# Will this change to a Trainium2 kernel pass its check?

The kernel runs 3 model parts in a row (w2v, aftf, olmo1) on the 8 cores of one Trainium2 chip. It is written with Tile and Bass and kept as a source tree under src/, which a build step joins into one file. The check builds it, runs it in the instruction-level simulator with the race detector on, and compares the outputs with a reference. The source before the change passes.

## The change

~~~diff
--- a/src/aftf/own.py
+++ b/src/aftf/own.py
@@ -16,21 +16,21 @@
         self.z, self.h = space.tile(wide, F32, "aftf_z"), space.tile(wide, BF16, "aftf_h2")
         env.nc.gpsimd.tensor_tensor(self.res[:], x, env.cols["aftf_b_o"].unsqueeze(2).broadcast_to(wide), ALU.add)
         cols = env.cols
-        self.norm = FeatureNorm(env, space, 4, self.z[:], self.zb, EPS, "aftf_fn2", cols["aftf_g_m"])
+        self.norm = FeatureNorm(env, space, 4, self.zb[:], self.zb, EPS, "aftf_fn2", cols["aftf_g_m"])
     def project(self):
-        nc = self.env.nc
-        acc = Accumulators(self.env, (3,), OWN, "aftf_o_ps")
-        first = project(self.env, acc, lambda k: self.w_o[k // 4].view[:, k % 4, :], lambda k: self.own[:, k, :])
-        acc.drain(lambda ps, m: nc.vector.tensor_tensor(self.z[:, m, :], ps, self.res[:, m, :], ALU.add))
-        nc.scalar.copy(self.zb[:], self.z[:])
+        self.acc = Accumulators(self.env, (3,), OWN, "aftf_o_ps")
+        first = project(self.env, self.acc, lambda k: self.w_o[k // 4].view[:, k % 4, :], lambda k: self.own[:, k, :])
+        self._add(self.zb)
         for block in self.w_o:
             block.done()
         return first
+    def _add(self, out):
+        self.acc.drain(lambda ps, m: self.env.nc.vector.tensor_tensor(out[:, m, :], ps, self.res[:, m, :], ALU.add))
     def second_norm(self):
         cols, wide = self.env.cols, [P, KT, OWN]
         load = tables.switch(self.env, tables.LOGEXP)
         self.norm.mean()
-        self.norm.variance(load, then=tables.GELU)
+        self.norm.variance(load, then=tables.GELU, beside=lambda: self._add(self.z))
         self.norm.finish(self.h)
         self.env.nc.gpsimd.tensor_tensor(self.z[:], self.z[:], cols["aftf_b_mdown"].unsqueeze(2).broadcast_to(wide), ALU.add)
 
--- a/src/common/mlp.py
+++ b/src/common/mlp.py
@@ -35,13 +35,13 @@
         (j, i), counter = divmod(t, TILES), self.act_count
         up = self.weights[j][0]
         self.touched += [up, self.h, ps]
-        self.gelus += [ps, hid, self.b_up[0]]
+        self.gelus += [ps, hid, self.b_up]
         wait(nc.tensor, counter, self.gelu_at.get(t - len(self.ups)))
         for k in range(KT):
             w = up[:].rearrange("p (k n) -> p k n", k=KT)[:, k, i * P : (i + 1) * P]
             last = nc.tensor.matmul(ps[:], w, self.act(k), start=k == 0, stop=k == KT - 1)
         wait(nc.scalar, self.pe, self.pe.up(last))
-        self.gelu_at[t] = counter.up(nc.scalar.activation(hid[:], ps[:], ACT.Gelu_apprx_tanh, bias=self.b_up[1][:, t : t + 1]))
+        self.gelu_at[t] = counter.up(nc.scalar.activation(hid[:], ps[:], ACT.Gelu_apprx_tanh, bias=self.b_up[:, t : t + 1]))
     def _down(self, done, t):
         nc, hid, (j, i) = self.env.nc, self.hids[t % len(self.hids)], divmod(t, TILES)
         down = self.weights[j][1]
--- a/src/common/norm.py
+++ b/src/common/norm.py
@@ -60,9 +60,11 @@
         if load is not None:
             keep_behind(self.env, first, load)
         return tables.switch(self.env, then, behind=last) if then else None
-    def variance(self, load=None, then=None):
+    def variance(self, load=None, then=None, beside=None):
         self.spread()
         self.gained()
+        if beside is not None:
+            beside()
         return self.root(load, then)
     def finish(self, out):
         nc, row = self.env.nc, self.rstd[:].unsqueeze(1).broadcast_to([P, KT // len(self.parts), self.n])
--- a/src/olmo1/finish.py
+++ b/src/olmo1/finish.py
@@ -4,8 +4,9 @@
     env.links.scatter([(land, rows[:])], "R t (S c) -> S (R t) c", behind)
     res = space.tile([P, ROW_TILES, OUT], BF16, "olmo_res")
     return res, env.nc.sync.dma_start(res[:], land[0:TOKENS, :].rearrange("(t p) c -> p t c", p=P))
-def send_share(env, land, part, t, behind):
-    env.links.scatter([(land.share[t][:], part[:])], "R p (S c) -> S p R c", behind)
+def send_share(env, land, part, t, behind, half=None):
+    cols = slice(0, OUT) if half is None else slice(half * OUT // 2, (half + 1) * OUT // 2)
+    env.links.scatter([(land.share[t][:, :, cols], part[:])], "R p (S c) -> S p R c", behind)
 def add_shares(env, land, res, t):
     nc = env.nc
     ps = env.arena.bank(4 + t, [P, OUT], F32, "share_ps")
--- a/src/olmo1/glu.py
+++ b/src/olmo1/glu.py
@@ -1,4 +1,4 @@
-from src.common.base import ACT, ALU, BANK, BF16, F32, KT, P
+from src.common.base import ACT, ALU, BANK, BF16, CORES, F32, KT, P
 from src.common.section import free, section, wait
 from src.olmo1.config import BLOCK, HID_TILES, SENDERS, TOKENS, WIDTH
 TILES = BLOCK // P
@@ -56,29 +56,34 @@
 class Down:
     def __init__(self, env, blocks, hid):
         self.env, self.blocks, self.hid = env, blocks, hid
+    @staticmethod
+    def _chunk(x, c):
+        return x.rearrange("p (s c t) -> p s c t", s=CORES, t=BANK // CORES)[:, :, c, :]
     def _products(self, t, c, ps):
-        rows, cols = slice(t * P, (t + 1) * P), slice(c * BANK, (c + 1) * BANK)
+        rows = slice(t * P, (t + 1) * P)
         def product(i):
-            w = self.blocks[i // 2].view[:, i % 2, cols]
+            w = self._chunk(self.blocks[i // 2].view[:, i % 2, :], c)
             return self.env.nc.tensor.matmul(ps[:], self.hid[:, i, rows], w, start=i == 0, stop=i == HID_TILES - 1)
         return [product(i) for i in range(HID_TILES)]
+    def _keep(self, copy, part, c, ps):
+        return copy(self._chunk(part[:], c), ps[:].rearrange("p (s t) -> p s t", s=CORES))
     def _banks(self, t):
         return [self.env.arena.bank(4 * (1 - t) + c, [P, BANK], F32, "down_ps") for c in range(WIDTH // BANK)]
     def first(self, part):
         nc, starts = self.env.nc, []
         for c, ps in enumerate(self._banks(0)):
             starts.append(self._products(0, c, ps)[-1])
-            copy = nc.vector.tensor_copy if c % 2 else nc.scalar.copy
-            copy(part[:, c * BANK : (c + 1) * BANK], ps[:])
+            self._keep(nc.vector.tensor_copy if c % 2 else nc.scalar.copy, part, c, ps)
         return starts[0]
-    def second(self, part):
-        env, nc, banks = self.env, self.env.nc, self._banks(1)
+    def second(self, part, half):
+        env, nc, chunks = self.env, self.env.nc, range(2 * half, 2 * half + 2)
+        banks = [self._banks(1)[c] for c in chunks]
         pe, act, dve = (env.counters[n] for n in ("pe", "act", "dve"))
         with section(env, "down", pe, act, dve) as done:
-            for c, ps in enumerate(banks):
+            for c, ps in zip(chunks, banks):
                 engine, copy, counter = (nc.vector, nc.vector.tensor_copy, dve) if c % 2 else (nc.scalar, nc.scalar.copy, act)
                 wait(engine, pe, pe.up(self._products(1, c, ps)[-1]))
-                counter.up(copy(part[:, c * BANK : (c + 1) * BANK], ps[:]))
+                counter.up(self._keep(copy, part, c % 2, ps))
             free(done, pe, [self.hid, *banks, *(b.slot for b in self.blocks)])
             free(done, act, [part, *banks[0::2]])
             free(done, dve, [part, *banks[1::2]])
--- a/src/olmo1/plan.py
+++ b/src/olmo1/plan.py
@@ -27,14 +27,16 @@
     def first_half(self):
         self.products.rest(range(2, HID_TILES // 2))
         self.hid = self.products.rest(range(HID_TILES // 2, HID_TILES))
-        self.parts = [self.space.tile([P, WIDTH], BF16, f"part{t}") for t in range(ROW_TILES)]
+        self.parts = [self.space.tile([P, WIDTH], BF16, "part0")]
         self.down = glu.Down(self.env, self.weights.down, self.hid)
         return self.down.first(self.parts[0])
     def second_half(self, lands):
         env = self.env
         finish.send_share(env, lands, self.parts[0], 0, self.arrived)
-        self.down.second(self.parts[1])
-        finish.send_share(env, lands, self.parts[1], 1, self.arrived)
+        halves = [self.space.tile([P, WIDTH // 2], BF16, f"part1_{i}") for i in range(2)]
+        for i, part in enumerate(halves):
+            self.down.second(part, i)
+            finish.send_share(env, lands, part, 1, self.arrived, i)
         for t in range(ROW_TILES):
             if t:
                 warm(env, 6, 2.5)
--- a/src/schedule.py
+++ b/src/schedule.py
@@ -34,18 +34,18 @@
             w2v.project(lands)
             w2v.mlp(lands, aftf.prepare)
             aftf.enter(w2v.next_tokens(), w2v.space.over(), lands.h1, w2v)
-            w2v.fill(6)
+            w2v.fill(9)
             fold = olmo1.start_fold()
             fold.step(1)
             odd_sent = w2v.send_next(y0, aftf.keys())
             aftf.mix(lands.mix1, w2v.fill)
             env.links.arrive(odd_sent, [y0])
-            w2v.fill(5)
+            w2v.fill(7)
             fold.step(2)
             aftf.project(lands.mix1)
-        with session(env, SecondLands(env, y0), 13) as lands:
+        with session(env, SecondLands(env, y0), 14) as lands:
             aftf.second_norm(lands.h2)
-            w2v.fill(10)
+            w2v.fill(9)
             y1, summed = aftf.mlp(lands.share, fold, lambda: w2v.finish(lands.rest_share))
             olmo1.weights.load_last(env, summed)
             olmo1.enter(y1, lands.unit)
--- a/src/w2v/own.py
+++ b/src/w2v/own.py
@@ -1,10 +1,11 @@
 import concourse.bass as bass
 from src.common.base import ALU, BF16, D, F32, KT, P
-from src.common.norm import FeatureNorm
+from src.common.mlp import TILES
+from src.common.norm import FeatureNorm, bias_through
 from src.common.order import wait_for
 from src.common.project import Accumulators, project
 from src.common.rows import from_rows
-from src.w2v.config import EPS, EVEN, HEAD_ROWS, ODD, OWN, TAIL
+from src.w2v.config import EPS, EVEN, HEAD_ROWS, HID, ODD, OWN, TAIL
 def load_rows(env, space):
     queue, x, n = env.nc.sync, env.ins["w2v_x"], EVEN + ODD
     pid = queue.partition_id()
@@ -28,16 +29,26 @@
         self.env, self.w_o, self.mix, self.z, self.res = env, w_o, mix, z[:, :, cols], res[:, :, cols]
         self.cols, self.acc = cols, Accumulators(env, banks, n, f"{name}_o_ps")
         self.zb = space.tile([P, KT, n], BF16, f"{name}_zb")
-        gain, bias = env.cols["w2v_g_m"], env.cols["w2v_b_m"]
-        self.norm = FeatureNorm(env, space, stat, self.z, self.zb, EPS, name, gain, bias, kept)
+        self.norm = FeatureNorm(env, space, stat, self.zb[:], self.zb, EPS, name, env.cols["w2v_g_m"], kept=kept)
     def project(self, ms=range(KT)):
         return project(self.env, self.acc, lambda k: self.w_o[k // 4].view[:, k % 4, :], lambda k: self.mix[:, k, self.cols], ms)
-    def add(self):
-        nc = self.env.nc
-        self.acc.drain(lambda ps, m: nc.vector.tensor_tensor(self.z[:, m, :], ps, self.res[:, m, :], ALU.add))
-        nc.scalar.copy(self.zb[:], self.z)
+    def add(self, out):
+        self.acc.drain(lambda ps, m: self.env.nc.vector.tensor_tensor(out[:, m, :], ps, self.res[:, m, :], ALU.add))
+    def mean(self):
+        self.add(self.zb)
+        self.norm.mean()
+    def keep(self):
+        self.norm.gained()
+        self.add(self.z)
     def finish(self, h):
         return self.norm.finish(h)
+def up_bias(env, weights):
+    shift, out = env.hold.tile([P, KT], BF16, "w2v_shift_m"), env.hold.tile([P, HID // P], F32, "w2v_up_bias")
+    env.nc.vector.tensor_copy(shift[:], env.cols["w2v_b_m"])
+    views = [up[:].rearrange("p (k n) -> p k n", k=KT) for up, _ in weights]
+    tile = lambda i, k: views[i // TILES][:, k, i % TILES * P : (i % TILES + 1) * P]
+    bias_through(env, 4, tile, shift, env.cols["w2v_b_up"], out[:], "w2v_up_bias")
+    return out
 def add_bias(env, z, behind):
     bias = env.cols["w2v_b_down"]
     wait_for(env, env.nc.gpsimd.tensor_tensor(z[:], z[:], bias.unsqueeze(2).broadcast_to([P, KT, OWN]), ALU.add), behind)
--- a/src/w2v/plan.py
+++ b/src/w2v/plan.py
@@ -32,32 +32,32 @@
         assert scratch.at - env.arena.base["work"] == W2V_BYTES
         res = own.residual(env, scratch, *self.rows)
         ahead = own.Part(env, w_o, lands.mix, res, self.z, NEXT, (0,), 3, scratch, None, "w2v_next")
-        behind = own.Part(env, w_o, lands.mix, res, self.z, REST, (1, 2), 1, scratch, self.side.over(), "w2v_rest")
-        warm(env, 5, 3.0)
+        behind = own.Part(env, w_o, lands.mix, res, self.z, REST, (1, 2), 5, scratch, self.side.over(), "w2v_rest")
+        self.b_up = own.up_bias(env, self.weights.mlp)
+        warm(env, 5, 1.0)
         ahead.project()
-        ahead.add()
         behind.project(range(0, KT // 2))
-        ahead.norm.mean()
+        ahead.mean()
         behind.project(range(KT // 2, KT))
         for block in w_o:
             block.done()
-        ahead.norm.variance()
+        ahead.norm.spread()
+        ahead.keep()
+        ahead.norm.root()
         ahead.finish(self.h_next[:])
         env.links.quad_gather(lands.next[:], self.h_next[:].rearrange("p k t -> p (k t)"))
-        behind.add()
-        warm(env, 4, 2.0)
-        behind.norm.mean()
+        warm(env, 4, 1.5)
+        behind.mean()
         env.stream.more(3, behind.norm.spread())
-        behind.norm.gained()
+        behind.keep()
         behind.norm.root(then=tables.GELU)
         normed = behind.finish(self.h_rest[:])
         env.links.quad_gather(lands.rest[:], self.h_rest[:].rearrange("p k t -> p (k t)"))
         own.add_bias(env, self.z, normed)
         self.thirds, self.land = list(range(THIRDS)), lands.rest
     def _pass(self, land, cols, acc, banks, space, name):
-        act, b_up = land[:].rearrange("p q (k t) -> p q k t", k=KT), (self.env.cols.tiles["w2v"], self.env.cols["w2v_b_up"])
-        n = QUAD * (cols.stop - cols.start)
-        return Pass(self.env, self.weights.mlp, land, lambda k: act[:, :, k, cols], n, b_up, acc, banks, space, name)
+        act, n = land[:].rearrange("p q (k t) -> p q k t", k=KT), QUAD * (cols.stop - cols.start)
+        return Pass(self.env, self.weights.mlp, land, lambda k: act[:, :, k, cols], n, self.b_up, acc, banks, space, name)
     def mlp(self, lands, beside):
         env, nc = self.env, self.env.nc
         acc = Accumulators(env, (4, 5, 6, 7), QUAD * ODD, "w2v_acc")
~~~

## Review

The change touches norm sources, PSUM banks, scatter halves, a session count of 14 and bias tiles. The first question is what FeatureNorm in src/common/norm.py does with its source, its bias and the functions spread, gained, root, and what bias_through in the same file is.

~~~text
$ cat -n src/common/norm.py | sed -n '1,80p'
1	from src.common import tables
2	from src.common.base import ACT, ALU, BF16, D, F32, KT, P
3	from src.common.order import keep_behind
4	def inverse_std(env, out, var, eps):
5	    first = env.nc.scalar.activation(out, var, ACT.Ln, bias=env.consts.eps[eps][: var.shape[0], :])
6	    return first, env.nc.scalar.activation(out, out, ACT.Exp, scale=-0.5)
7	class RowStats:
8	    def __init__(self, env, space, most, turns):
9	        stats, aggr = env.nc.vector.BN_STATS_DIM, env.nc.vector.BN_AGGR_DIM
10	        self.env, self.most, self.taken, self.last = env, most, [], None
11	        self.stats = space.turns(turns, [P, 2, stats], F32, "row_stats")
12	        self.mv = space.turns(turns, [P, most, aggr], F32, "row_mv")
13	        self.minus = space.turns(turns, [P, most], F32, "row_minus")
14	        self.rstd = space.turns(turns, [P, most], F32, "row_rstd")
15	    def take(self, x, name):
16	        nc, stats = self.env.nc, self.stats()
17	        if not self.taken:
18	            self.open = self.mv()
19	        for h in range(2):
20	            nc.vector.bn_stats(stats[:, h, :], x[:, h * (D // 2) : (h + 1) * (D // 2)])
21	        self.last = nc.vector.bn_aggr(self.open[:, len(self.taken), :], stats[:].rearrange("p h s -> p (h s)"))
22	        self.taken.append(name)
23	    def close(self, eps):
24	        n, mv, minus, rstd = len(self.taken), self.open, self.minus(), self.rstd()
25	        self.env.nc.vector.tensor_scalar(minus[:, :n], mv[:, :n, 0], -1.0, None, ALU.mult)
26	        inverse_std(self.env, rstd[:, :n], mv[:, :n, 1], eps)
27	        names, self.taken = self.taken, []
28	        return {t: (minus[:, i : i + 1], rstd[:, i : i + 1]) for i, t in enumerate(names)}
29	class FeatureNorm:
30	    def __init__(self, env, space, bank, z, zb, eps, name, gain=None, bias=None, kept=None):
31	        self.env, self.z, self.zb, self.eps, self.n, self.gain, self.bias = env, z, zb, eps, z.shape[2], gain, bias
32	        kept, wide = kept or space, [P, KT, self.n]
33	        parts = 2 if self.n > P else 1
34	        self.parts = [slice(i * KT // parts, (i + 1) * KT // parts) for i in range(parts)]
35	        self.c = kept.tile(wide, F32, f"{name}_centred")
36	        self.sq = space.tile(wide, BF16, f"{name}_square")
37	        self.rstd = kept.tile([P, self.n], F32, f"{name}_rstd")
38	        self.stat = lambda what: env.arena.bank(bank, [P, self.n], F32, f"{name}_{what}")
39	    def _average(self, x, what):
40	        out = self.stat(what)
41	        for k in range(KT):
42	            self.last = self.env.nc.tensor.matmul(out[:], self.env.consts.mean[:], x[:, k, :], start=k == 0, stop=k == KT - 1)
43	        return out
44	    def _columns(self, column, half):
45	        return column[:, half].unsqueeze(2).broadcast_to([P, KT // len(self.parts), self.n])
46	    def mean(self):
47	        nc, mean = self.env.nc, self._average(self.zb, "mean")
48	        row = mean[:].unsqueeze(1).broadcast_to([P, KT // len(self.parts), self.n])
49	        for half in self.parts:
50	            nc.vector.tensor_tensor(self.c[:, half, :], self.z[:, half, :], row, ALU.subtract)
51	            nc.scalar.activation(self.sq[:, half, :], self.c[:, half, :], ACT.Square)
52	    def gained(self):
53	        for half in self.parts if self.gain is not None else ():
54	            self.env.nc.vector.tensor_tensor(self.c[:, half, :], self.c[:, half, :], self._columns(self.gain, half), ALU.mult)
55	    def spread(self):
56	        self.var = self._average(self.sq, "var")
57	        return self.last
58	    def root(self, load=None, then=None):
59	        first, last = inverse_std(self.env, self.rstd[:], self.var[:], self.eps)
60	        if load is not None:
61	            keep_behind(self.env, first, load)
62	        return tables.switch(self.env, then, behind=last) if then else None
63	    def variance(self, load=None, then=None):
64	        self.spread()
65	        self.gained()
66	        return self.root(load, then)
67	    def finish(self, out):
68	        nc, row = self.env.nc, self.rstd[:].unsqueeze(1).broadcast_to([P, KT // len(self.parts), self.n])
69	        for half in self.parts:
70	            product = out if self.bias is None else self.c
71	            last = nc.vector.tensor_tensor(product[:, half, :], self.c[:, half, :], row, ALU.mult)
72	        for half in self.parts if self.bias is not None else ():
73	            last = nc.vector.tensor_tensor(out[:, half, :], self.c[:, half, :], self._columns(self.bias, half), ALU.add)
74	        return last
75	def bias_through(env, bank, weights, shift, own, out, name):
76	    tiles = out.shape[1]
77	    ps = env.arena.bank(bank, [P, tiles], F32, f"{name}_ps")
78	    for i in range(tiles):
79	        for k in range(KT):
80	            env.nc.tensor.matmul(ps[:, i : i + 1], weights(i, k), shift[:, k : k + 1], start=k == 0, stop=k == KT - 1)
~~~

norm.py showed that the mean uses zb and the centring reads z on the vector engine, and that bias_through fills a bank by matmuls in lines 75-80. The next question is how src/w2v/plan.py orders Parts, mlp passes, holds and weights.

~~~text
$ cat -n src/w2v/plan.py | sed -n '1,80p'
1	from src.common import tables
2	from src.common.base import BF16, F32, KT, P, QUAD
3	from src.common.mlp import Pass
4	from src.common.project import Accumulators
5	from src.common.warm import warm
6	from src.aftf.config import W2V_BYTES
7	from src.w2v import output, own
8	from src.w2v.attend import attend
9	from src.w2v.config import EVEN, NEXT, NEXT_BYTES_AT, ODD, OWN, REST, REST_AT, REST_END, TAIL, THIRD, THIRDS, VECTORS
10	from src.w2v.loads import Weights, loads
11	class W2v:
12	    def __init__(self, env):
13	        self.env, self.weights = env, Weights(env, env.stream.plan(loads(env.ins)))
14	        self.y = env.hold.tile([P, KT, OWN], BF16, "y0")
15	    def attend(self, land, side, more_loads):
16	        env = self.env
17	        def small_loads():
18	            env.cols.load(env, env.hold, 6, "w2v", VECTORS, env.nc.sync)
19	            more_loads()
20	            self.side = side.sub(4096)
21	            self.rows = own.load_rows(env, self.side.over())
22	        attend(env, small_loads, self.weights, land)
23	        env.cols.turn(env, "w2v")
24	    def project(self, lands):
25	        env, w_o, self.space = self.env, self.weights.w_o, self.env.arena.space("work")
26	        self.z = self.space.tile([P, KT, OWN], F32, "w2v_z")
27	        self.h_next = self.space.tile([P, KT, ODD], BF16, "w2v_h_next")
28	        self.h_rest = self.space.tile([P, KT, TAIL + EVEN], BF16, "w2v_h_rest")
29	        self.hids = self.space.sub(1024)
30	        self.rest_parts = self.space.tile([P, QUAD, THIRDS, KT, THIRD], BF16, "w2v_rest_parts")
31	        self.scratch = scratch = self.space.over()
32	        assert scratch.at - env.arena.base["work"] == W2V_BYTES
33	        res = own.residual(env, scratch, *self.rows)
34	        ahead = own.Part(env, w_o, lands.mix, res, self.z, NEXT, (0,), 3, scratch, None, "w2v_next")
35	        behind = own.Part(env, w_o, lands.mix, res, self.z, REST, (1, 2), 1, scratch, self.side.over(), "w2v_rest")
36	        warm(env, 5, 3.0)
37	        ahead.project()
38	        ahead.add()
39	        behind.project(range(0, KT // 2))
40	        ahead.norm.mean()
41	        behind.project(range(KT // 2, KT))
42	        for block in w_o:
43	            block.done()
44	        ahead.norm.variance()
45	        ahead.finish(self.h_next[:])
46	        env.links.quad_gather(lands.next[:], self.h_next[:].rearrange("p k t -> p (k t)"))
47	        behind.add()
48	        warm(env, 4, 2.0)
49	        behind.norm.mean()
50	        env.stream.more(3, behind.norm.spread())
51	        behind.norm.gained()
52	        behind.norm.root(then=tables.GELU)
53	        normed = behind.finish(self.h_rest[:])
54	        env.links.quad_gather(lands.rest[:], self.h_rest[:].rearrange("p k t -> p (k t)"))
55	        own.add_bias(env, self.z, normed)
56	        self.thirds, self.land = list(range(THIRDS)), lands.rest
57	    def _pass(self, land, cols, acc, banks, space, name):
58	        act, b_up = land[:].rearrange("p q (k t) -> p q k t", k=KT), (self.env.cols.tiles["w2v"], self.env.cols["w2v_b_up"])
59	        n = QUAD * (cols.stop - cols.start)
60	        return Pass(self.env, self.weights.mlp, land, lambda k: act[:, :, k, cols], n, b_up, acc, banks, space, name)
61	    def mlp(self, lands, beside):
62	        env, nc = self.env, self.env.nc
63	        acc = Accumulators(env, (4, 5, 6, 7), QUAD * ODD, "w2v_acc")
64	        self._pass(lands.next, slice(0, ODD), acc, (0, 3), self.scratch, "w2v_next_mlp").run()
65	        parts = self.scratch.tile([P, QUAD, KT, ODD], BF16, "w2v_next_parts")
66	        def keep(ps, m):
67	            copy = nc.vector.tensor_copy if m.start // acc.per % 2 else nc.scalar.copy
68	            copy(parts[:, :, m, :].rearrange("p q m t -> p m q t"), ps.rearrange("p m (q t) -> p m q t", q=QUAD))
69	        acc.drain(keep)
70	        env.links.quad_scatter(lands.next_share[:], parts[:].rearrange("p q m t -> p q (m t)"))
71	        beside()
72	        total = output.total(env, lands.next_share, 0, slice(0, KT * ODD))
73	        output.add_up(env, total[:].rearrange("p (m t) -> p m t", m=KT), self.z, self.y, NEXT)
74	        self._next_third()
75	    def _next_third(self):
76	        env, i = self.env, self.thirds[0]
77	        self.acc = Accumulators(env, (6, 7), QUAD * THIRD, f"w2v_acc{i}")
78	        space = env.arena.space("work", skip=self.hids.at - env.arena.base["work"], size=1024)
79	        self.rest = self._pass(self.land, slice(i * THIRD, (i + 1) * THIRD), self.acc, (0, 5), space, f"w2v_rest_mlp{i}")
80	    def fill(self, count):
~~~

This call asks in what order src/schedule.py, lines 1-59, opens its sessions and which counts it passes to them.

~~~text
$ cat -n src/schedule.py | sed -n '1,59p'
1	from contextlib import ExitStack
2	from src.aftf.plan import Aftf
3	from src.common.arena import SIDE, SLOTS, Arena
4	from src.common.base import BF16, D, ENG, P
5	from src.common.columns import Columns
6	from src.common.consts import Consts
7	from src.common.env import Env
8	from src.common.exchange import session
9	from src.common.lands import FirstLands, SecondLands
10	from src.common.section import Counter
11	from src.common.stream import SLOT, Stream
12	from src.olmo1 import config as olmo1_config
13	from src.olmo1.plan import Olmo1
14	from src.w2v.plan import W2v
15	def begin(stack, tc, ins, outs):
16	    env = Env(tc, tc.nc, ins, outs)
17	    env.arena = Arena(stack, tc)
18	    env.hold = env.arena.space("hold")
19	    stack.enter_context(tc.manual_schedule(engines={ENG.PE, ENG.SP, ENG.Activation, ENG.DVE}))
20	    env.consts, env.cols = Consts(env), Columns()
21	    env.counters = {engine: Counter(env, engine) for engine in ("pe", "act", "dve")}
22	    env.stream = Stream(env, env.arena.space("ring").turns(SLOTS, [P, SLOT], BF16, "slot"))
23	    return env
24	def run(tc, ins, outs):
25	    with ExitStack() as stack:
26	        env = begin(stack, tc, ins, outs)
27	        w2v, aftf, olmo1 = W2v(env), Aftf(env), Olmo1(env)
28	        y0 = env.nc.dram_tensor("land_y0", [1280, D], BF16)[:, :]
29	        with session(env, FirstLands(env, y0), 7) as lands:
30	            side = env.arena.space("lands", skip=SIDE)
31	            w2v.attend(lands.mix, side, lambda: aftf.small_loads(side, olmo1_config.VECTORS))
32	            env.cols.turn(env, "rest")
33	            aftf.near.exponentials()
34	            w2v.project(lands)
35	            w2v.mlp(lands, aftf.prepare)
36	            aftf.enter(w2v.next_tokens(), w2v.space.over(), lands.h1, w2v)
37	            w2v.fill(6)
38	            fold = olmo1.start_fold()
39	            fold.step(1)
40	            odd_sent = w2v.send_next(y0, aftf.keys())
41	            aftf.mix(lands.mix1, w2v.fill)
42	            env.links.arrive(odd_sent, [y0])
43	            w2v.fill(5)
44	            fold.step(2)
45	            aftf.project(lands.mix1)
46	        with session(env, SecondLands(env, y0), 13) as lands:
47	            aftf.second_norm(lands.h2)
48	            w2v.fill(10)
49	            y1, summed = aftf.mlp(lands.share, fold, lambda: w2v.finish(lands.rest_share))
50	            olmo1.weights.load_last(env, summed)
51	            olmo1.enter(y1, lands.unit)
52	            w2v.add_rest(lands.rest_share)
53	            first = olmo1.hidden(lands.unit)
54	            rest_sent = w2v.send_rest(y0, first)
55	            y1_sent = olmo1.send_rows(lands, first)
56	            env.links.store(outs[0][:, :], y0, rest_sent)
57	            env.links.store(outs[1][:, :], lands.y1, y1_sent)
58	            olmo1.first_half()
59	            olmo1.second_half(lands)
~~~

This call asks how src/common/exchange.py, lines 1-74, counts sends and arrivals, since the change splits one scatter into two.

~~~text
$ cat -n src/common/exchange.py | sed -n '1,74p'
1	from contextlib import contextmanager
2	import concourse.bass as bass
3	from src.common.base import ALL, CORES, ENG, QUAD
4	from src.common.order import wait_for
5	from src.common.routes import ARMS, ENGINES, engines_into_first, quad, route_to_first
6	class Links:
7	    def __init__(self, env, cc):
8	        self.env, self.cc, self.free = env, cc, list(cc.sems)
9	    def gather(self, pairs, pattern, behind=None):
10	        self._send(pairs, dict(repeat=pattern), behind)
11	    def gather_halves(self, lands, h, senders=CORES):
12	        flat, n = [land[:].rearrange("p r k t -> p r (k t)") for land in lands], h.shape[1] * h.shape[2] // len(lands)
13	        own = h[:].rearrange("p k t -> p (k t)")
14	        pairs = [(land, own[:, i * n : (i + 1) * n]) for i, land in enumerate(flat)]
15	        if senders == CORES:
16	            for pair in pairs:
17	                self.gather([pair], "R p f -> S p R f")
18	            return
19	        sems = [self.free.pop(0) for _ in pairs]
20	        for arm in self.env.tc.SwitchCoreId([ENG.Pool], n=ARMS):
21	            for sem, (dst, src) in zip(sems, pairs):
22	                if arm.logical % CORES < senders:
23	                    inc = self.cc.remote_dma_broadcast_einops(dst, src, remote_sem=sem, repeat="R p f -> S p R f")
24	        for sem, (dst, _) in zip(sems, pairs):
25	            self.cc.wait_inc(sem, inc * senders // CORES, acquire=[dst])
26	    def scatter(self, pairs, pattern, behind=None):
27	        self._send(pairs, dict(rearrange=pattern), behind)
28	    def _send(self, pairs, how, behind=None):
29	        sem, total = self.free.pop(0), 0
30	        for dst, src in pairs:
31	            total += self.cc.remote_dma_broadcast_einops(dst, src, remote_sem=sem, **how)
32	            wait_for(self.env, self.cc.last_trigger, behind)
33	        self.cc.wait_inc(sem, total, acquire=[dst for dst, _ in pairs])
34	    def quad_gather(self, land, src):
35	        self._quad(land, lambda me, i: (land[:, me, :], src))
36	    def quad_scatter(self, land, src):
37	        self._quad(land, lambda me, i: (land[:, me, :], src[:, i, :]))
38	    def _quad(self, land, part):
39	        sem = self.free.pop(0)
40	        for arm in self.env.tc.SwitchCoreId([ENG.Pool], n=ARMS):
41	            me, cores = quad(arm)
42	            pieces = []
43	            for i, core in enumerate(cores):
44	                (dst, src), where = part(me, i), dict(rid=core.rid, pnc=core.pnc, write_sem=sem.sem) if core is not None else {}
45	                pieces.append(([bass.Src(src)], [bass.Dst(dst, **where)]))
46	            self.cc.remote_dma_fused([bass.RemoteDMATransfer(dma_engine_mask=ENGINES, pieces=pieces)])
47	        self.cc.wait_inc(sem, ENGINES.bit_length() * (QUAD - 1), acquire=[land])
48	    def to_first(self, pairs, behind=None):
49	        env, sem = self.env, self.free.pop(0)
50	        for arm in env.tc.SwitchCoreId([ENG.Pool], n=ARMS):
51	            rank, first, mask = route_to_first(arm)
52	            for dst, src in pairs:
53	                if rank == 0 and dst(0) is not None:
54	                    wait_for(env, env.nc.gpsimd.dma_start(dst(0), src), behind)
55	                elif rank:
56	                    route = dict(pid=first.pnc, routing_id=first.rid, dma_engine_mask=mask)
57	                    wait_for(env, self.cc.remote_dma(dst(rank), src, remote_sem=sem, **route), behind)
58	        return sem, len(pairs)
59	    def arrive(self, sent, lands):
60	        sem, count = sent
61	        for arm in self.env.tc.SwitchCoreId([ENG.Pool], n=ARMS):
62	            if arm.logical % CORES == 0:
63	                self.cc.wait_inc(sem, count * engines_into_first(arm), acquire=lands)
64	    def store(self, out, land, sent):
65	        env = self.env
66	        for arm in env.tc.SwitchCoreId([ENG.Pool], n=ARMS):
67	            if arm.logical % CORES == 0:
68	                self.cc.wait_inc(sent[0], sent[1] * engines_into_first(arm), acquire=[land])
69	                env.nc.gpsimd.dma_start(out, land)
70	@contextmanager
71	def session(env, lands, sems):
72	    with env.tc.collective(replica_groups=ALL, shared_outs=lands.all(), sems=sems) as cc:
73	        env.links = Links(env, cc)
74	        yield lands
~~~

A hazard opened so far: up_bias on the tensor engine may wait for ring slots. Plan line 36 stands where up_bias is inserted, before the w_o blocks are done in lines 42-43. This call asks in which order src/w2v/loads.py plans the w_o and mlp weights, and which of them are resident.

~~~text
$ cat -n src/w2v/loads.py | sed -n '1,21p'
1	from src.common.base import BF16, KT, P
2	from src.common.mlp import BLOCK, TILES
3	from src.common.stream import SLOT, fetch, row_tiles
4	from src.w2v.config import HID
5	def loads(ins):
6	    w_o = row_tiles(ins["w2v_w_o"])
7	    return [w_o[:, 0:4, :], w_o[:, 4:8, :]]
8	class Weights:
9	    def __init__(self, env, blocks):
10	        self.env, self.w_o, n = env, blocks, HID // BLOCK
11	        space = env.arena.space("mlp")
12	        self.mlp = [[space.tile([P, SLOT], BF16, f"w2v_{side}{j}") for side in ("up", "down")] for j in range(n)]
13	        self.sems = [env.tc.alloc_semaphore(f"w2v_mlp{i}") for i in range(2 * n)]
14	    def load_mlp(self, behind):
15	        env, ins = self.env, self.env.ins
16	        up, down = row_tiles(ins["w2v_w_up"]), row_tiles(ins["w2v_w_down"])
17	        for j, tiles in enumerate(self.mlp):
18	            srcs = up[:, :, j * BLOCK : (j + 1) * BLOCK], down[:, j * TILES : (j + 1) * TILES, :]
19	            for side, (tile, src) in enumerate(zip(tiles, srcs)):
20	                dst = tile[:].rearrange("p (k n) -> p k n", k=(KT, TILES)[side])
21	                fetch(env, self.sems[2 * j + side], tile, [(dst, src)], behind=behind)
~~~

The exchange.py lines showed one semaphore taken per scatter, gather or quad send. This call asks how src/common/section.py tracks tiles and frees them, because Down.second now opens two sections over the same hid and slots.

~~~text
$ cat -n src/common/section.py | sed -n '1,23p'
1	from contextlib import contextmanager
2	class Counter:
3	    def __init__(self, env, engine):
4	        self.sem, self.value = env.tc.alloc_semaphore(f"{engine}_count"), 0
5	    def up(self, instruction):
6	        instruction.then_inc(self.sem, 1)
7	        self.value += 1
8	        return self.value
9	@contextmanager
10	def section(env, name, *counters):
11	    done = {}
12	    for counter in counters:
13	        counter.value = 0
14	    with env.tc.tile_critical(name=name, done=done):
15	        yield done
16	def free(done, counter, tiles, value=None):
17	    value = counter.value if value is None else value
18	    if value:
19	        held = done.setdefault((counter.sem, value), [])
20	        held += [t for t in tiles if not any(t is h for h in held)]
21	def wait(engine, counter, value):
22	    if value is not None:
23	        engine.wait_ge(counter.sem, value)
~~~

The w2v plan showed b_up passed as a pair of a tile and a view in line 58; the change passes one tile. This call asks how src/common/mlp.py waits on and frees those tiles.

~~~text
$ cat -n src/common/mlp.py | sed -n '1,58p'
1	from src.common.base import ACT, BF16, F32, KT, P
2	from src.common.section import free, section, wait
3	BLOCK = 512
4	TILES = BLOCK // P
5	class Pass:
6	    LEAD = 2
7	    def __init__(self, env, weights, h, act, n, b_up, acc, banks, space, name):
8	        self.env, self.weights, self.h, self.act, self.n, self.b_up, self.acc = env, weights, h, act, n, b_up, acc
9	        self.count, self.at = len(weights) * TILES, 0
10	        self.new_ups = lambda: [env.arena.bank(b, [P, n], F32, f"{name}_up{b}") for b in banks]
11	        self.hids = [space.tile([P, n], BF16, f"{name}_hid{i}") for i in range(self.LEAD + 2)]
12	        self.pe, self.act_count = env.counters["pe"], env.counters["act"]
13	    def left(self):
14	        return self.count + self.LEAD - self.at
15	    def run(self):
16	        self.step(self.left())
17	    def step(self, count):
18	        steps = range(self.at, self.at + min(count, self.left()))
19	        self.at += len(steps)
20	        self.gelu_at, self.acc_at, self.touched, self.gelus = {}, {}, [], []
21	        self.ups = self.new_ups()
22	        with section(self.env, "mlp", self.pe, self.act_count) as done:
23	            for t in steps:
24	                if t < self.count:
25	                    self._up(t)
26	                if t >= self.LEAD:
27	                    self._down(done, t - self.LEAD)
28	            free(done, self.pe, [x for x in self.touched if not (self.acc_at and any(x is b for b in self.acc.held))])
29	            for i, value in self.acc_at.items():
30	                free(done, self.pe, [self.acc.held[i]], value)
31	            free(done, self.act_count, self.gelus)
32	        return len(steps)
33	    def _up(self, t):
34	        nc, ps, hid = self.env.nc, self.ups[t % len(self.ups)], self.hids[t % len(self.hids)]
35	        (j, i), counter = divmod(t, TILES), self.act_count
36	        up = self.weights[j][0]
37	        self.touched += [up, self.h, ps]
38	        self.gelus += [ps, hid, self.b_up[0]]
39	        wait(nc.tensor, counter, self.gelu_at.get(t - len(self.ups)))
40	        for k in range(KT):
41	            w = up[:].rearrange("p (k n) -> p k n", k=KT)[:, k, i * P : (i + 1) * P]
42	            last = nc.tensor.matmul(ps[:], w, self.act(k), start=k == 0, stop=k == KT - 1)
43	        wait(nc.scalar, self.pe, self.pe.up(last))
44	        self.gelu_at[t] = counter.up(nc.scalar.activation(hid[:], ps[:], ACT.Gelu_apprx_tanh, bias=self.b_up[1][:, t : t + 1]))
45	    def _down(self, done, t):
46	        nc, hid, (j, i) = self.env.nc, self.hids[t % len(self.hids)], divmod(t, TILES)
47	        down = self.weights[j][1]
48	        final = t == self.count - 1
49	        self.touched += [down, hid, *(() if final else self.acc.held)]
50	        wait(nc.tensor, self.act_count, self.gelu_at.get(t))
51	        for m in range(KT):
52	            start = t == 0 and self.acc.opens_bank(m)
53	            w = down[:].rearrange("p (i n) -> p i n", i=TILES)[:, i, m * P : (m + 1) * P]
54	            last = nc.tensor.matmul(self.acc[m], w, hid[:], start=start, stop=final, skip_group_check=True)
55	            if final and (m + 1) % self.acc.per == 0:
56	                self.acc_at[m // self.acc.per] = self.pe.up(last)
57	        if not final:
58	            self.pe.up(last)
~~~

section.py showed that each section restarts its counters at zero and hands (semaphore, value) pairs to tile_critical. The schedule showed first_half and second_half at lines 58-59, the end of the second session. This call asks how src/olmo1/glu.py runs the down products and which tiles its sections free.

~~~text
$ cat -n src/olmo1/glu.py | sed -n '1,80p'
1	from src.common.base import ACT, ALU, BANK, BF16, F32, KT, P
2	from src.common.section import free, section, wait
3	from src.olmo1.config import BLOCK, HID_TILES, SENDERS, TOKENS, WIDTH
4	TILES = BLOCK // P
5	class Hidden:
6	    def __init__(self, env, space, blocks, unit):
7	        self.env, self.blocks, self.unit = env, blocks, unit
8	        self.hid = space.tile([P, HID_TILES, TOKENS], BF16, "olmo_hid")
9	        self.silus = [space.tile([P, TOKENS], F32, f"silu{i}") for i in range(2)]
10	        self.sides = [[env.arena.bank(2 * side + i, [P, TOKENS], F32, f"glu_ps{side}{i}") for i in range(2)] for side in range(2)]
11	    def _products(self, i, side, ks=range(KT)):
12	        b, i4 = divmod(i, TILES)
13	        blocks, c = self.blocks[4 * b + 2 * side : 4 * b + 2 * side + 2], slice(i4 * P, i4 * P + P)
14	        ps, half = self.sides[side][i % 2], KT // 2
15	        def product(k):
16	            act, w = self.unit[k // half][:, 0:SENDERS, k % half, :], blocks[k // half].views[0][:, k % half, c]
17	            return self.env.nc.tensor.matmul(ps[:], w, act, start=k == 0, stop=k == KT - 1, skip_group_check=True)
18	        return [product(k) for k in ks]
19	    def _silu(self, i):
20	        return self.env.nc.scalar.activation(self.silus[i % 2][:], self.sides[0][i % 2][:], ACT.Silu)
21	    def _mult(self, i):
22	        return self.env.nc.vector.tensor_tensor(self.hid[:, i, :], self.silus[i % 2][:], self.sides[1][i % 2][:], ALU.mult)
23	    def first(self):
24	        both = [(i, side) for i in range(2) for side in range(2)]
25	        start = [self._products(i, side, range(KT // 2))[0] for i, side in both][0]
26	        for i, side in both:
27	            self._products(i, side, range(KT // 2, KT))
28	            if side:
29	                self._silu(i)
30	                self._mult(i)
31	        return start
32	    def rest(self, tiles):
33	        env, nc = self.env, self.env.nc
34	        pe, act, dve = (env.counters[n] for n in ("pe", "act", "dve"))
35	        silu_at, mult_at = {}, {}
36	        with section(env, "glu", pe, act, dve) as done:
37	            for i in tiles:
38	                wait(nc.tensor, act, silu_at.get(i - 2))
39	                gate = pe.up(self._products(i, 0)[-1])
40	                wait(nc.tensor, dve, mult_at.get(i - 2))
41	                up = pe.up(self._products(i, 1)[-1])
42	                wait(nc.scalar, dve, mult_at.get(i - 2))
43	                wait(nc.scalar, pe, gate)
44	                silu_at[i] = act.up(self._silu(i))
45	                wait(nc.vector, act, silu_at[i])
46	                wait(nc.vector, pe, up)
47	                mult_at[i] = dve.up(self._mult(i))
48	                if i % TILES == TILES - 1:
49	                    free(done, pe, [b.slot for b in self.blocks[i - TILES + 1 : i + 1]])
50	            free(done, pe, [*self.unit, *self.sides[0], *self.sides[1]])
51	            free(done, act, [*self.sides[0], *self.silus])
52	            free(done, dve, [*self.sides[1], *self.silus, self.hid])
53	        for block in self.blocks[: tiles.stop // TILES * TILES]:
54	            block.done()
55	        return self.hid
56	class Down:
57	    def __init__(self, env, blocks, hid):
58	        self.env, self.blocks, self.hid = env, blocks, hid
59	    def _products(self, t, c, ps):
60	        rows, cols = slice(t * P, (t + 1) * P), slice(c * BANK, (c + 1) * BANK)
61	        def product(i):
62	            w = self.blocks[i // 2].view[:, i % 2, cols]
63	            return self.env.nc.tensor.matmul(ps[:], self.hid[:, i, rows], w, start=i == 0, stop=i == HID_TILES - 1)
64	        return [product(i) for i in range(HID_TILES)]
65	    def _banks(self, t):
66	        return [self.env.arena.bank(4 * (1 - t) + c, [P, BANK], F32, "down_ps") for c in range(WIDTH // BANK)]
67	    def first(self, part):
68	        nc, starts = self.env.nc, []
69	        for c, ps in enumerate(self._banks(0)):
70	            starts.append(self._products(0, c, ps)[-1])
71	            copy = nc.vector.tensor_copy if c % 2 else nc.scalar.copy
72	            copy(part[:, c * BANK : (c + 1) * BANK], ps[:])
73	        return starts[0]
74	    def second(self, part):
75	        env, nc, banks = self.env, self.env.nc, self._banks(1)
76	        pe, act, dve = (env.counters[n] for n in ("pe", "act", "dve"))
77	        with section(env, "down", pe, act, dve) as done:
78	            for c, ps in enumerate(banks):
79	                engine, copy, counter = (nc.vector, nc.vector.tensor_copy, dve) if c % 2 else (nc.scalar, nc.scalar.copy, act)
80	                wait(engine, pe, pe.up(self._products(1, c, ps)[-1]))
~~~

The schedule showed aftf.enter, keys, mix and project around w2v.fill. This call asks which banks and spaces src/aftf/plan.py, lines 1-63, hands out in these steps, so that bank 3 and the residual can be followed.

~~~text
$ cat -n src/aftf/plan.py | sed -n '1,63p'
1	from src.common import tables
2	from src.common.base import BF16, KT, P
3	from src.aftf import own
4	from src.aftf.config import OWN, TOKENS, VECTORS
5	from src.aftf.features import Features, biases
6	from src.aftf.loads import Weights, loads
7	from src.aftf.mlp import SharedMlp
8	from src.aftf.near import Near
9	class Aftf:
10	    def __init__(self, env):
11	        self.env, self.weights = env, Weights(env.stream.plan(loads(env.ins)))
12	    def small_loads(self, side, more_vectors):
13	        env = self.env
14	        env.cols.load(env, env.hold, 7, "rest", VECTORS + more_vectors, env.nc.sync)
15	        self.near = Near(env, side)
16	    def prepare(self):
17	        self.near.turn()
18	        self.bias = biases(self.env, self.weights)
19	        self.near.keep()
20	    def enter(self, x, space, land, w2v):
21	        env, self.x, self.space = self.env, x, space
22	        load = tables.switch(env, tables.LOGEXP)
23	        norm = own.first_norm(env, space, x)
24	        h = space.tile([P, KT, OWN], BF16, "aftf_h")
25	        self.mixed = space.tile([P, TOKENS], BF16, "aftf_mix")
26	        norm.mean()
27	        w2v.turn_next()
28	        norm.variance(load, then=tables.GELU)
29	        own.gather_norm(env, norm, h, land)
30	        self.features = Features(env, space.over(), self.weights, self.bias, land, self.near.turned)
31	    def keys(self):
32	        self.features.keys()
33	        self.env.stream.more(3, self.features.first)
34	        return self.features.first
35	    def mix(self, land, fill):
36	        f = self.features
37	        f.values()
38	        f.turn_keys()
39	        fill(1)
40	        f.denominator()
41	        f.gates()
42	        f.turn_values()
43	        fill(1)
44	        f.mix(self.mixed[:])
45	        self.env.links.scatter([(land[:], self.mixed[:])], "R p (S a) -> S p R a")
46	    def project(self, land):
47	        self.own = own.Own(self.env, self.space.over(), self.x, self.weights.w_o, land)
48	        self.env.stream.more(2, self.own.project())
49	    def second_norm(self, land):
50	        self.own.second_norm()
51	        self.env.links.gather_halves(land, self.own.h)
52	        self.shared = SharedMlp(self.env, self.own.space.over(), self.weights, land, self.env.cols["aftf_b_mup"])
53	    def mlp(self, land, fold, rest):
54	        env, m = self.env, self.shared
55	        m.biases()
56	        fold.step(3)
57	        env.stream.more(3, m.up())
58	        fold.step(2)
59	        m.down()
60	        m.send(land)
61	        rest()
62	        y = env.hold.tile([P, KT, OWN], BF16, "y1")
63	        return y, m.add_up(land, self.own.z, y)
~~~

mlp.py lines 38 and 44 take b_up as a pair before the change. This call asks whether src/aftf/mlp.py, lines 1-60, uses Pass or the pair as well, and which banks it takes after second_norm.

~~~text
$ cat -n src/aftf/mlp.py | sed -n '1,60p'
1	from src.common.base import ACT, ALU, BF16, CORES, F32, KT, P
2	from src.common.norm import bias_through
3	from src.common.section import free, section, wait
4	from src.aftf.config import HID_TILES, OWN, TOKENS, W2V_BYTES
5	class SharedMlp:
6	    def __init__(self, env, space, weights, h, b_up):
7	        self.env, self.weights, self.h, self.b_up = env, weights, h, b_up
8	        self.hid = space.tile([P, HID_TILES, TOKENS], BF16, "aftf_hid")
9	        work = env.arena.space("work", skip=W2V_BYTES)
10	        self.parts = [work.tile([P, CORES, KT // 2, OWN], BF16, f"aftf_part{i}") for i in range(2)]
11	        self.ups = [env.arena.bank(i, [P, TOKENS], F32, f"aftf_up_ps{i}") for i in range(HID_TILES)]
12	    def biases(self):
13	        env, up = self.env, self.weights.up.view
14	        shift = env.hold.tile([P, KT], BF16, "aftf_shift_m")
15	        env.nc.vector.tensor_copy(shift[:], env.cols["aftf_b_m"])
16	        self.bias = env.hold.tile([P, HID_TILES], F32, "aftf_up_bias")
17	        bias_through(env, 4, lambda i, k: up[:, k, i * P : (i + 1) * P], shift, self.b_up, self.bias[:], "aftf_up_bias")
18	    def up(self):
19	        nc, up, first = self.env.nc, self.weights.up.view, None
20	        for half in range(2):
21	            for i, ps in enumerate(self.ups):
22	                for k in range(half * KT // 2, (half + 1) * KT // 2):
23	                    act = self.h[half][:, :, k % (KT // 2), :]
24	                    mm = nc.tensor.matmul(ps[:], up[:, k, i * P : (i + 1) * P], act, start=k == 0, stop=k == KT - 1, skip_group_check=True)
25	                    first = first or mm
26	                if half:
27	                    nc.scalar.activation(self.hid[:, i, :], ps[:], ACT.Gelu_apprx_tanh, bias=self.bias[:, i : i + 1])
28	        self.weights.up.done()
29	        return first
30	    def down(self):
31	        env, nc, weights = self.env, self.env.nc, self.weights.down
32	        pe, act = env.counters["pe"], env.counters["act"]
33	        banks = [env.arena.bank(b, [P, TOKENS], F32, f"aftf_down_ps{b}") for b in range(HID_TILES)]
34	        emptied = {}
35	        with section(env, "aftf_down", pe, act) as done:
36	            for m in range(KT):
37	                ps, (half, at) = banks[m % len(banks)], divmod(m, KT // 2)
38	                wait(nc.tensor, act, emptied.get(m - len(banks)))
39	                for i in range(HID_TILES):
40	                    w = weights.view[:, i, m * P : (m + 1) * P]
41	                    last = nc.tensor.matmul(ps[:], w, self.hid[:, i, :], start=i == 0, stop=i == HID_TILES - 1)
42	                wait(nc.scalar, pe, pe.up(last))
43	                copy = nc.scalar.copy(self.parts[half][:, :, at, :], ps[:].rearrange("p (s t) -> p s t", t=OWN))
44	                emptied[m] = act.up(copy)
45	                if at == KT // 2 - 1:
46	                    free(done, act, [self.parts[half]])
47	            free(done, pe, [self.hid, weights.slot, *banks])
48	            free(done, act, banks)
49	        weights.done()
50	    def send(self, lands):
51	        flat = "p s m t -> p s (m t)"
52	        self.env.links.scatter([(land[:], part[:].rearrange(flat)) for land, part in zip(lands, self.parts)], "R p S a -> S p R a")
53	    def add_up(self, lands, z, y):
54	        nc, ps, first = self.env.nc, self.env.arena.bank(4, [P, 2, KT // 2 * OWN], F32, "aftf_sum_ps"), None
55	        for half, land in enumerate(lands):
56	            for r in range(CORES):
57	                mm = nc.tensor.matmul(ps[:, half], self.env.consts.identity[:], land[:, r, :], start=r == 0, stop=r == CORES - 1)
58	                first = first or mm
59	        nc.vector.tensor_tensor(y[:].rearrange("p m t -> p (m t)"), ps[:].rearrange("p h c -> p (h c)"), z[:].rearrange("p m t -> p (m t)"), ALU.add)
60	        return first
~~~

The change moves which third steps run inside aftf.mix: a step with t < count uses up bank 0 or 5 by parity of its number (mlp.py lines 24 and 34). This call asks which banks src/aftf/features.py holds across turn_keys, denominator, gates and mix.

~~~text
$ cat -n src/aftf/features.py | sed -n '1,62p'
1	from src.common.base import ACT, ALU, AX, BF16, F32, KT, P
2	from src.common.norm import bias_through
3	from src.aftf.config import TILES, TOKENS
4	def biases(env, weights):
5	    kvq, shift, out = weights.kvq.views, env.hold.tile([P, KT], BF16, "aftf_shift_a"), env.hold.tile([P, 3], F32, "kvq_bias")
6	    env.nc.vector.tensor_copy(shift[:], env.cols["aftf_b_a"])
7	    bias_through(env, 0, lambda j, k: kvq[j][:, k, :], shift, env.cols["aftf_b_k", 3], out[:], "kvq_bias")
8	    return out
9	class Features:
10	    def __init__(self, env, space, weights, bias, h, near_t):
11	        self.env, self.weights, self.bias, self.h, self.near_t, self.first = env, weights, bias, h, near_t, None
12	        flat = [P, TOKENS]
13	        self.heavy, self.held = space.tile(flat, BF16, "heavy"), space.tile(flat, BF16, "heavy_v")
14	        self.gate, self.gated, self.inv = (space.tile(flat, F32, n) for n in ("gate", "gated", "den_inv"))
15	        self.rows = {n: space.tile([P, TILES, P], BF16, f"{n}_rows") for n in ("num", "den")}
16	        self.columns = {n: space.tile([P, 1], F32, n) for n in ("k_top", "k_shift", "half_bq")}
17	    def _project(self, j, bank):
18	        ps = self.env.arena.bank(bank, [P, TOKENS], F32, f"aftf_proj{j}")
19	        for k in range(KT):
20	            mm = self.env.nc.tensor.matmul(ps[:], self.weights.kvq.views[j][:, k, :], self.h[:, :, k, :], start=k == 0, stop=k == KT - 1)
21	            self.first = self.first or mm
22	        return ps
23	    def keys(self):
24	        nc, b, ps = self.env.nc, self.bias[:, 0:1], self._project(0, 3)
25	        top, shift = self.columns["k_top"], self.columns["k_shift"]
26	        nc.vector.tensor_reduce(top[:], ps[:], axis=AX.X, op=ALU.max)
27	        nc.vector.tensor_tensor(top[:], top[:], b, ALU.add)
28	        nc.vector.tensor_tensor(shift[:], b, top[:], ALU.subtract)
29	        nc.scalar.activation(self.heavy[:], ps[:], ACT.Exp, bias=shift[:])
30	    def values(self):
31	        ps = self._project(1, 2)
32	        self.env.nc.vector.scalar_tensor_tensor(self.held[:], ps[:], self.bias[:, 1:2], self.heavy[:], ALU.add, ALU.mult)
33	    def gates(self):
34	        nc, ps, half = self.env.nc, self._project(2, 3), self.columns["half_bq"]
35	        nc.gpsimd.tensor_scalar(half[:], self.bias[:, 2:3], 0.5, None, ALU.mult)
36	        nc.scalar.activation(self.gate[:], ps[:], ACT.Tanh, bias=half[:], scale=0.5)
37	        nc.gpsimd.tensor_scalar(self.gate[:], self.gate[:], 1.0, 0.5, ALU.add, ALU.mult)
38	        self.weights.kvq.done()
39	    def _turn(self, x, name, bank):
40	        ps = self.env.arena.bank(bank, [P, TILES, P], BF16, f"{name}_turn")
41	        for t in range(TILES):
42	            self.env.nc.tensor.transpose(ps[:, t, :], x[:, t * P : (t + 1) * P], self.env.consts.identity[:])
43	        return ps
44	    def turn_keys(self):
45	        den = self._turn(self.heavy, "den", 4)
46	        self.env.nc.vector.tensor_copy(self.rows["den"][:], den[:])
47	    def turn_values(self):
48	        num = self._turn(self.held, "num", 2)
49	        self.env.nc.scalar.copy(self.rows["num"][:], num[:])
50	    def _sum(self, name, bank):
51	        acc = self.env.arena.bank(bank, [P, TOKENS], F32, f"{name}_ps")
52	        for r in range(TILES):
53	            c = slice(r * P, TOKENS)
54	            rows, near = self.rows[name][:, r, :], self.near_t[:, r, c]
55	            self.env.nc.tensor.matmul(acc[:, c], rows, near, start=r == 0, stop=r == TILES - 1, skip_group_check=True)
56	        return acc
57	    def denominator(self):
58	        self.env.nc.vector.reciprocal(self.inv[:], self._sum("den", 4)[:])
59	    def mix(self, out):
60	        nc, num = self.env.nc, self._sum("num", 2)
61	        nc.vector.tensor_tensor(self.gated[:], num[:], self.gate[:], ALU.mult)
62	        nc.vector.tensor_tensor(out, self.gated[:], self.inv[:], ALU.mult)
~~~

The steps of the class Features in features.py use banks 2, 3 and 4, not 0, 5, 6 or 7, so the moved third steps meet no bank of theirs; biases (line 7) takes bank 0, but it is called from aftf.prepare, before the thirds begin. The loads showed mlp weights resident in the mlp zone and fetched by load_mlp. This call asks which tiles src/w2v places, where load_mlp is called and what its config values are.

~~~text
$ grep -rnE 'load_mlp|hold\.|^[A-Z_, ]+ = |more\(|resume|pause|behind=' src/w2v
src/w2v/config.py:2:TOKENS = 1280
src/w2v/config.py:3:TILES = TOKENS // P
src/w2v/config.py:4:SEG = 640
src/w2v/config.py:5:SEGS = TOKENS // SEG
src/w2v/config.py:6:SEG_TILES = SEG // P
src/w2v/config.py:7:E = 64
src/w2v/config.py:8:HEADS = 2
src/w2v/config.py:9:SCALE = 0.125
src/w2v/config.py:10:EPS = 1e-5
src/w2v/config.py:11:CHUNKS = (((0, 2), (2, 5)), ((0, 3), (3, 5)))
src/w2v/config.py:12:HALF = SEG // 2
src/w2v/config.py:13:TAIL, EVEN, ODD = 32, 64, 64
src/w2v/config.py:14:OWN = TAIL + EVEN + ODD
src/w2v/config.py:15:REST = slice(0, TAIL + EVEN)
src/w2v/config.py:16:NEXT = slice(TAIL + EVEN, OWN)
src/w2v/config.py:17:HEAD_ROWS = 1024
src/w2v/config.py:18:REST_AT, REST_END = 5120, 5120 + 2 * 2048
src/w2v/config.py:19:NEXT_BYTES_AT = 34 * 1024
src/w2v/config.py:20:HID = 1024
src/w2v/config.py:21:THIRD = 32
src/w2v/config.py:22:THIRDS = (TAIL + EVEN) // THIRD
src/w2v/config.py:23:VECTORS = ["w2v_b_o", "w2v_g_m", "w2v_b_m", "w2v_b_up", "w2v_b_down"]
src/w2v/plan.py:14:        self.y = env.hold.tile([P, KT, OWN], BF16, "y0")
src/w2v/plan.py:50:        env.stream.more(3, behind.norm.spread())
src/w2v/loads.py:14:    def load_mlp(self, behind):
src/w2v/loads.py:21:                fetch(env, self.sems[2 * j + side], tile, [(dst, src)], behind=behind)
src/w2v/attend.py:10:ENTER = [
src/w2v/attend.py:17:M, D = ("M",), ("D",)
src/w2v/attend.py:18:PROJECT = [
src/w2v/attend.py:24:MIX_FIRST = [
src/w2v/attend.py:28:MIX_SECOND = [
src/w2v/attend.py:56:        "L": lambda n: env.stream.more(n, entry.stats.last),
src/w2v/attend.py:57:        "U": lambda: weights.load_mlp(entry.stats.last),
src/w2v/qkv.py:4:HOW = {(0, 0, 0): "act", (0, 0, 1): "pool", (0, 1, 0): "pool", (0, 1, 1): "pool", (1, 0, 0): "act", (1, 0, 1): "dve", (1, 1, 0): "act", (1, 1, 1): "dve"}
src/w2v/qkv.py:29:        self.bias = env.hold.tile([P, 3], F32, "qkv_bias")
src/w2v/qkv.py:34:        self.gain, self.shift = (env.hold.tile([P, KT], BF16, f"norm_{n}") for n in "gb")
src/w2v/qkv.py:35:        self.rows = env.hold.tile([3, P], BF16, "qkv_bias_rows")
src/w2v/qkv.py:49:            self.own = env.hold.tile([P, 3], F32, "qkv_own_bias")
src/w2v/entry.py:5:LOADS = ((0, 1), (1, 1), (2, 1), (3, 1), (4, 1), (5, 2), (7, 2), (9, 1))
~~~

What does the check print for the changed kernel, and does any hazard fire?

## Verdict

1. The change centres from zb, adds z late, folds b_m into the w2v up bias, moves fills and halves the last share.
2. Late adds: w2v acc holds banks 0, 1 and 2; stats now use 3 and 5 (bank 1 would have collided). The aftf acc in bank 3 is drained in second_norm before SharedMlp reserves banks 0-3; the norm uses 4. Residuals are read before later tiles are written.
3. up_bias: mlp weights lie in their own zone, fetched behind entry statistics, not ring slots freed by w_o. No cycle is seen in the lines read; the position of load_mlp in attend is likely earlier.
4. Fills: the steps of the thirds use banks 0, 5, 6, 7; the class Features uses 2, 3, 4. The third's last step alone still releases acc through acc_at.
5. Second down section: each section restarts its counters at zero. Chunks lay each core's columns out by s, c and t, matching the halves.
6. Semaphores: one scatter more, 13 to 14. Any limit for sems stayed unread, so this remains open, as does the broadcast's piece size. This weighs most; refusal is judged unlikely.

Forecast: passes.

## The check

~~~text
tile_stack_w2v_aftf_olmo1.py: 44 modules, 1684 lines
Relative error of output 0 in the simulator: 3.576e-03
Relative error of output 1 in the simulator: 4.559e-03
Relative error of output 2 in the simulator: 5.598e-03
1 passed
~~~

## What the pass rests on

The check printed one pass, with errors from 3.576e-03 to 5.598e-03, so no hazard fired. The bank of the second w2v norm, moved from 1 to 5, seems the choice that guards the late add. Does this page say whether a last use traced later counts?

~~~text
$ cat -n docs/trainium-docs/programming-models/02-tile.md | sed -n '44,56p'
(library or docs, not printed)
~~~

The pass left open what the guard on bank 5 is worth. This call asks whether the argument 5 of the behind Part and the banks (1, 2) stand on a line of src/w2v/plan.py that occurs once.

~~~text
$ grep -rnE 'own\.Part\(|behind\.(mean|keep|project)|warm\(env' src/w2v/plan.py
34:        ahead = own.Part(env, w_o, lands.mix, res, self.z, NEXT, (0,), 3, scratch, None, "w2v_next")
35:        behind = own.Part(env, w_o, lands.mix, res, self.z, REST, (1, 2), 5, scratch, self.side.over(), "w2v_rest")
37:        warm(env, 5, 1.0)
39:        behind.project(range(0, KT // 2))
41:        behind.project(range(KT // 2, KT))
49:        warm(env, 4, 1.5)
50:        behind.mean()
52:        behind.keep()
~~~

Line 48 of the page, on tiles placed with offset=, makes the first write of a tile wait for the last use of the tiles that were written before it in those bytes, without saying how a use traced later is treated; line 35 of plan.py is unique and holds the bank. Do the lines that follow name a cycle or an error there?

~~~text
$ cat -n docs/trainium-docs/programming-models/02-tile.md | sed -n '57,70p'
(library or docs, not printed)
~~~

plan.py lines 50 and 52 put the mean before keep, so a read of bank 1 follows a write by the norm if both share it. This call asks how the Tile stub words release and slot waits for such a tile.

~~~text
$ grep -rnE '[Rr]elease|last use|overlap|waiting for' lib/concourse/tile_rust.pyi
(library or docs, not printed)
~~~

Line 62 of the page, on tiles placed with offset=, has the compile end in a deadlock message when a single instruction reads a tile and writes a different tile over its bytes; the stub lines named release without a rule for a slot wait. Does the norm in bank 1 block the second add of the behind Part?

Line 35 of src/w2v/plan.py puts the statistics of the behind Part in bank 5, away from its accumulators in banks 1 and 2, which keep reads a second time after the mean. With the old bank 1, the first mean matmul should wait for the last use of the bank 1 accumulator, the late add on the vector engine. That add stands behind the centring of norm.py line 50, which needs the mean. Under manual order this is a cycle: the build should likely stop with a deadlock on a tile slot.

~~~diff
--- a/src/w2v/plan.py
+++ b/src/w2v/plan.py
@@ -32,7 +32,7 @@
         assert scratch.at - env.arena.base["work"] == W2V_BYTES
         res = own.residual(env, scratch, *self.rows)
         ahead = own.Part(env, w_o, lands.mix, res, self.z, NEXT, (0,), 3, scratch, None, "w2v_next")
-        behind = own.Part(env, w_o, lands.mix, res, self.z, REST, (1, 2), 5, scratch, self.side.over(), "w2v_rest")
+        behind = own.Part(env, w_o, lands.mix, res, self.z, REST, (1, 2), 1, scratch, self.side.over(), "w2v_rest")
         self.b_up = own.up_bias(env, self.weights.mlp)
         warm(env, 5, 1.0)
         ahead.project()
~~~

Deadlock at the build: Tile's scheduler refuses the kernel because the mean tile in bank 1 waits for the accumulator's late add, which waits on the vector engine behind the centring that needs the mean.

~~~text
tile_stack_w2v_aftf_olmo1.py: 44 modules, 1684 lines
E   concourse.bass_interp.DeadlockException: Deadlock detected!
E   Tile w2v_rest_mean_1669 (needed by I-1670, InstMatmult from src/common/norm.py:42) is waiting for a slot of tag 'offset=2048 bytes=2048 bufs=1 align_bytes=32' of pool 'banks' (bufs=1); all of that tag's slots are held by w2v_rest_o_ps0_1168.
E   If the tiles on a line above must be live at the same time, raise bufs= for their tag or give some of them another tag.
E   If tiles on the same bytes must be live at the same time, give one of them other bytes, for example with offset= or a larger ring window.
Core 0 deadlocked waiting for tile slot w2v_rest_mean_1669 (space=PSUM, bytes=262144, tag=Some("offset=2048 bytes=2048 bufs=1 align_bytes=32_banks_98")) in I-1670
(cores stuck: [0]; every core's waits and its program are in check.log)
1 failed
~~~

## Why

In src/w2v/plan.py the changed kernel puts the statistics of the behind Part in bank 5, while its accumulators stay in banks 1 and 2. Its keep drains those accumulators a second time, after mean. With only the bank number set back to 1, the build stopped: w2v_rest_mean waited for a slot held by w2v_rest_o_ps0, whose late add in keep is traced after the centring that needs the mean. That run bears out the bank choice alone; the runs do not isolate the late aftf add, the moved fills, up_bias or the halved share.

Statistics of the behind Part in its accumulator's bank held where the one drain came before the mean and failed where a drain also followed it, while statistics in bank 5 held with that later drain.

Read before the verdict: src/common/norm.py:1-80, src/w2v/plan.py:1-80, src/schedule.py:1-59, src/common/exchange.py:1-74, src/w2v/loads.py:1-21, src/common/section.py:1-23, src/common/mlp.py:1-58, src/olmo1/glu.py:1-80, src/aftf/plan.py:1-63, src/aftf/mlp.py:1-60, src/aftf/features.py:1-62.
